# Will this change to a Trainium2 kernel pass its check?

The kernel runs 3 model parts in a row (siglip, confl, internlm) on the 8 cores of one Trainium2 chip. It is written with Tile and Bass and kept as a source tree under src/, which a build step joins into one file. The check builds it, runs it in the instruction-level simulator with the race detector on, and compares the outputs with a reference. The source before the change passes.

## The change

~~~diff
--- a/src/common/consts.py
+++ b/src/common/consts.py
@@ -1,6 +1,7 @@
 from concourse import mybir
 ALU = mybir.AluOpType
 AX = mybir.AxisListType
+EPS = (1e-06, 1e-05)
 def make(nc, a, s):
     p, v = nc.gpsimd, nc.vector
     ident, sel, gsum, selg, perm, fold = (a[n] for n in ("ident", "sel", "gsum", "selg", "perm", "fold"))
@@ -9,6 +10,10 @@
     p.affine_select(ident[:, :], ident[:, :], [[-1, 128]], ALU.is_equal, 0.0, base=0, channel_multiplier=1).then_inc(s.con_pool, 1)
     v.memset(sel[:, :, :], 0.0)
     v.memset(a["ones"][:, :], 1.0)
+    v.memset(a["ones1"][:, :], 1.0)
+    v.memset(a["eps"][:, :, 0:1], 0.0)
+    for i, eps in enumerate(EPS):
+        v.memset(a["eps"][:, i, 1:2], eps)
     v.wait_ge(s.con_pool, 1)
     v.drain()
     v.tensor_copy(a["ident32"][:, :], ident[:, :])
--- a/src/common/own.py
+++ b/src/common/own.py
@@ -1,7 +1,7 @@
 from concourse import mybir
 from src.common import exchange
 from src.common.exchange import ARRIVE
-from src.common.rsqrt import rsqrt
+from src.common.rsqrt import rsqrt1
 ALU = mybir.AluOpType
 BANK = 5
 BIAS = (0, 1, 4, 5, 6, 7)
@@ -13,13 +13,16 @@
     return (a["selh"], a["selgh"]) if k in DIRECT[h] and k in HALVED else (a["sel"], a["selg"])
 def stat(a, h):
     return a.bank[BANK + h][:, 500:502]
+def epsilon(nc, a, h, k, first):
+    nc.tensor.matmul(stat(a, h), a["ones1"][:, :], a["eps"][:, int(k > 0), :], start=first, stop=False, skip_group_check=True)
 def seed(nc, a, s, h, k, W):
     t, ps, direct = nc.tensor, a.f32(BANK + h, W), k in DIRECT[h]
     t.wait_ge(s.own_dve[h], 2 * k + 2)
     t.wait_ge(s.own_act[h], sum(j < k for j in DIRECT[h]))
     if direct:
         t.matmul(ps, a["ident32"][:, :], a["xown"][:, h, 0:W], start=True, stop=False, skip_group_check=True)
-    t.matmul(ps, ones(a, h, k)[1][:, :], a["brow"][:, BIAS[k], 0:W], start=not direct, stop=False, skip_group_check=True)
+    epsilon(nc, a, h, k, not direct)
+    t.matmul(ps, ones(a, h, k)[1][:, :], a["brow"][:, BIAS[k], 0:W], start=False, stop=False, skip_group_check=True)
 def total(nc, a, s, h, k, W):
     t, ps, recv, sel = nc.tensor, a.f32(BANK + h, W), a[f"recv{h}"], ones(a, h, k)[0]
     for u in range(2):
@@ -46,17 +49,15 @@
     v.scalar_tensor_tensor(mv[:, 1:2], mv[:, 0:1], mv[:, 0:1], mv[:, 1:2], ALU.mult, ALU.add).then_inc(s.own_dve[h], 1)
 def average(nc, a, s, h, k):
     nc.tensor.wait_ge(s.own_dve[h], 2 * k + 3)
-    nc.tensor.matmul(stat(a, h), a["gsum"][:, :], a["mv"][:, h, :], start=True, stop=True, skip_group_check=True).then_inc(s.own_pe[h], 1)
-def moments(nc, a, s, h, k, eps):
+    nc.tensor.matmul(stat(a, h), a["gsum"][:, :], a["mv"][:, h, :], start=False, stop=True, skip_group_check=True).then_inc(s.own_pe[h], 1)
+def moments(nc, a, s, h, k):
     v, ps, tot = nc.vector, stat(a, h), a["tot"][:, h, :]
     v.wait_ge(s.own_pe[h], 2 * k + 3)
-    v.tensor_scalar(tot[:, 1:2], ps[:, 1:2], eps, None, ALU.add)
-    v.drain()
-    v.scalar_tensor_tensor(tot[:, 2:3], ps[:, 0:1], ps[:, 0:1], tot[:, 1:2], ALU.mult, ALU.subtract)
-    return ps[:, 0:1], rsqrt(v, tot[:, 2:3], a["nw"][:, h, :, 0:1])
-def normalize(nc, a, s, h, k, W, eps, gain, bias):
+    v.tensor_scalar(tot[:, 2:3], ps[:, 0:1], ps[:, 0:1], ps[:, 1:2], ALU.mult, ALU.subtract)
+    return ps[:, 0:1], rsqrt1(v, tot[:, 2:3], a["nw"][:, h, :])
+def normalize(nc, a, s, h, k, W, gain, bias):
     v, xn, tmp = nc.vector, a[f"xn{h}"][:, 0:W], a[f"tmp{h}"][:, 0:W]
-    mean, r = moments(nc, a, s, h, k, eps)
+    mean, r = moments(nc, a, s, h, k)
     v.scalar_tensor_tensor(tmp, place(a, h, k, W), mean, gain, ALU.subtract, ALU.mult)
     v.drain()
     v.scalar_tensor_tensor(xn, tmp, r, bias, ALU.mult, ALU.add)
--- a/src/common/plan.py
+++ b/src/common/plan.py
@@ -14,12 +14,13 @@
 def constants():
     yield chain(0, 2176, ("ident", BF, 128, 128), ("sel", BF, 128, 2, 32), ("gsum", F, 128, 128), ("selg", BF, 4, 128),
                 ("perm", BF, 128, 128), ("fold", F, 128, 32), ("ident32", F, 128, 128), ("junk", F, 128, 8), ("ones", F, 128, 1))
+    yield chain(208352, 208896, ("ones1", F, 1, 128), ("eps", F, 1, 2, 2))
     yield chain(2176, 11072, ("biasA", BF, 128, 9), ("gainA", F, 128, 9), ("vecS", F, 128, 64),
                 ("vecC", F, 128, 64), ("taps", F, 128, 17), ("brow", BF, 4, 8, 288), ("qkvb", F, 128, 6))
 def owner():
     both = lambda name, dtype, n: ((name + "0", dtype, 128, n), (name + "1", dtype, 128, n))
     yield chain(11072, 22528, ("xown", F, 128, 2, 288), *both("xn", BF, 288), *both("tmp", F, 288),
-                *both("hsend", BF, 288), ("st", F, 128, 2, 6), ("mv", F, 128, 2, 2), ("tot", F, 128, 2, 4), ("nw", F, 128, 2, 2, 4),
+                *both("hsend", BF, 288), ("st", F, 128, 2, 6), ("mv", F, 128, 2, 2), ("tot", F, 128, 2, 4), ("nw", F, 128, 2, 8),
                 *both("y0_", BF, 288), *both("y1_", BF, 256), ("y2", BF, 128, 256),
                 ("selh", BF, 128, 2, 32), ("selgh", BF, 4, 128))
 def exchange():
--- a/src/common/rsqrt.py
+++ b/src/common/rsqrt.py
@@ -1,19 +1,29 @@
 from concourse import mybir
+from concourse.dve_ops import TENSOR_TENSOR_REDUCE
 ALU = mybir.AluOpType
 I32 = mybir.dt.int32
 MAGIC, STEPS = 1593770737, (1.6214944486454441, 1.889883464723885)
+def guess(v, y, nx):
+    v.drain()
+    v.tensor_scalar(y.bitcast(I32), nx.bitcast(I32), -0.5, float(MAGIC - (1 << 30)), ALU.mult, ALU.add)
+def rsqrt1(v, nx, w):
+    y, p, t, u, r = (w[:, i : i + 1] for i in range(5))
+    guess(v, y, nx)
+    v.drain()
+    v.custom_op(TENSOR_TENSOR_REDUCE, out=p, in0=y, in1=y, s0=STEPS[0], s1=nx, accum_out=t)
+    v.drain()
+    v.custom_op(TENSOR_TENSOR_REDUCE, out=r, in0=t, in1=t, s0=STEPS[1], s1=p, accum_out=u)
+    v.drain()
+    v.tensor_scalar(r, y, t, u, ALU.mult, ALU.mult)
+    return r
 def rsqrt(v, nx, w):
     y, a = w[:, 0, :], w[:, 1, :]
-    v.drain()
-    v.tensor_scalar(y.bitcast(I32), nx.bitcast(I32), -0.5, float(MAGIC - (1 << 30)), ALU.mult, ALU.add)
+    guess(v, y, nx)
     for step in STEPS:
         v.drain()
-        if y.shape[1] == 1:
-            v.scalar_tensor_tensor(a, y, y, nx, ALU.mult, ALU.mult)
-        else:
-            v.tensor_tensor(a, y, y, ALU.mult)
-            v.drain()
-            v.tensor_tensor(a, a, nx, ALU.mult)
+        v.tensor_tensor(a, y, y, ALU.mult)
+        v.drain()
+        v.tensor_tensor(a, a, nx, ALU.mult)
         v.drain()
         v.scalar_tensor_tensor(y, a, step, y, ALU.add, ALU.mult)
     return y
--- a/src/confl/chain.py
+++ b/src/confl/chain.py
@@ -1,5 +1,5 @@
 from src.common import own
-from src.confl.config import EPS, W
+from src.confl.config import W
 MOVES = ((0, 0, 256, 0, 0), (1, 0, 32, 0, 256), (1, 32, 224, 1, 0), (2, 0, 64, 1, 224), (2, 64, 192, 2, 0), (3, 0, 96, 2, 192), (3, 96, 160, 3, 0))
 def collect(nc, a, s, h, k, factor, seeded=False):
     seeded or own.seed(nc, a, s, h, k, W)
@@ -15,6 +15,7 @@
     t.wait_ge(s.y_dve, h + 1)
     for g, lo, n, src, first in MOVES:
         i = t.matmul(ps[32 * g : 32 * g + 32, lo : lo + n], a["ident"][:, 32 * src : 32 * src + 32], y[:, first : first + n], start=True, stop=True, skip_group_check=True)
+    own.epsilon(nc, a, h, k, False)
     i.then_inc(s.hand_pe, 1)
     v.wait_ge(s.hand_pe, h + 1)
     v.tensor_copy(x[:, 0:W], ps[:, 0:W])
@@ -24,10 +25,10 @@
     return a["normL"][:, 2 * n, :], a["normL"][:, 2 * n + 1, :]
 def settle(nc, a, s, h, k, n):
     own.average(nc, a, s, h, k)
-    own.normalize(nc, a, s, h, k, W, EPS, *norm(a, n))
+    own.normalize(nc, a, s, h, k, W, *norm(a, n))
 def final(nc, a, s, h, k):
     v, x, tmp, (gain, bias) = nc.vector, own.place(a, h, k, W), a[f"tmp{h}"][:, 0:W], norm(a, 4)
-    mean, r = own.moments(nc, a, s, h, k, EPS)
+    mean, r = own.moments(nc, a, s, h, k)
     v.scalar_tensor_tensor(tmp, x, mean, gain, own.ALU.subtract, own.ALU.mult)
     v.drain()
     v.scalar_tensor_tensor(a[f"y1_{h}"][:, :], tmp, r, bias, own.ALU.mult, own.ALU.add).then_inc(s.y_dve, 1)
--- a/src/internlm/spread.py
+++ b/src/internlm/spread.py
@@ -1,6 +1,6 @@
 from concourse import mybir
 from src.common import exchange
-from src.common.rsqrt import rsqrt
+from src.common.rsqrt import rsqrt1
 from src.internlm.config import EPS
 ALU = mybir.AluOpType
 BANK = 6
@@ -16,7 +16,7 @@
     v, tot, xn = nc.vector, a["tot"][:, 1, :], a["xn1"][:, 0:256]
     v.wait_ge(s.il_pe, 1)
     v.tensor_scalar(tot[:, 1:2], a.f32(BANK, 1), -1.0 / 256, -EPS, ALU.mult, ALU.add)
-    r = rsqrt(v, tot[:, 1:2], a["nw"][:, 1, :, 0:1])
+    r = rsqrt1(v, tot[:, 1:2], a["nw"][:, 1, :])
     v.drain()
     v.tensor_scalar(xn, a["y1_1"][:, :], r, None, ALU.mult)
     v.drain()
--- a/src/prologue.py
+++ b/src/prologue.py
@@ -29,8 +29,8 @@
 def weights(nc, a, s, stream, ins, rows):
     cplan.norm_rows(nc, s, ins, rows)
     nc.sync.wait_ge(s.gat[1], ARRIVE)
+    splan.load_rows(nc, a, s, stream, ins)
     splan.load_rest(nc, a, s, stream, ins)
-    splan.load_rows(nc, a, s, stream, ins)
     cplan.load(nc, a, stream, ins)
     cplan.norms(nc, a, s, rows)
 def later(nc, a, s, stream, ins):
--- a/src/schedule.py
+++ b/src/schedule.py
@@ -30,7 +30,6 @@
     warm(nc, a, 5, 4)
     schain.settle(nc, a, s, 0)
     own.launch(nc, a, s, 0, 0, 288)
-    cplan.load_gated(nc, a, s, ins, pid)
     schain.collect(nc, a, s, 1)
     warm(nc, a, 4, 4)
     schain.settle(nc, a, s, 1)
@@ -38,6 +37,7 @@
     warm(nc, a, 7, 4)
     up_bias = a["vecS"][:, vs.col["b_up"] : vs.col["b_up"] + 4], S("b_up_t")
     sff.up(nc, a, s, stream, 0, up_bias, {})
+    cplan.load_gated(nc, a, s, ins, pid)
     tables.loaded(nc, s, stream)
     tables.expand(nc, a, s, stream, a["taps"])
     cqkv.clear(nc, a, s)
--- a/src/siglip/attn.py
+++ b/src/siglip/attn.py
@@ -8,12 +8,10 @@
     mix = lambda hd, h: a["mixT"][0:DH, hd, h * 256 : h * 256 + 256]
     for sem in (s.qk_dve, s.qk_act, s.v_act, s.v_dve):
         nc.tensor.wait_ge(sem, 2)
-    for load in (plan.BO, plan.BD):
-        nc.tensor.wait_ge(*stream.at(load))
-    nc.vector.wait_ge(s.norm_in, 128)
     half0 = project(nc, a, s, stream, 0)
     attention.run(nc, a, s, 0, q, k, v, mix, lambda hd: a["qkvb"][0:DH, 4 + hd : 5 + hd], DH, 0, 5, {8: half0[0:3], 9: half0[3:6]})
     mlp.down(project(nc, a, s, stream, 1), {})
+    chain.loaded(nc, s, stream)
     chain.collect(nc, a, s, 0)
 def project(nc, a, s, stream, h):
     lhs = lambda m, u: a["mixT"][:, m, h * 256 + u * 128 : h * 256 + u * 128 + 128]
--- a/src/siglip/chain.py
+++ b/src/siglip/chain.py
@@ -1,10 +1,15 @@
 from src.common import own
-from src.siglip.config import EPS, W
+from src.siglip import plan
+from src.siglip.config import W
+def loaded(nc, s, stream):
+    for load in (plan.BO, plan.BD):
+        nc.tensor.wait_ge(*stream.at(load))
+    nc.vector.wait_ge(s.norm_in, 128)
 def collect(nc, a, s, h):
     own.seed(nc, a, s, h, 0, W)
     own.total(nc, a, s, h, 0, W)
     own.update(nc, a, s, h, 0, W)
 def settle(nc, a, s, h):
     own.average(nc, a, s, h, 0)
-    own.normalize(nc, a, s, h, 0, W, EPS, a["normS"][:, 0, :], a["normS"][:, 1, :])
+    own.normalize(nc, a, s, h, 0, W, a["normS"][:, 0, :], a["normS"][:, 1, :])
 
--- a/src/siglip/config.py
+++ b/src/siglip/config.py
@@ -1,5 +1,5 @@
 D, K, W = 1152, 9, 288
 DH, HEADS, QKV = 72, 2, 144
-SCALE, EPS = 0.11785113, 1e-06
+SCALE = 0.11785113
 FF = [128, 128, 128, 128, 26]
 
--- a/src/siglip/entry.py
+++ b/src/siglip/entry.py
@@ -1,6 +1,6 @@
 from concourse import bass, mybir
 from src.common import own
-from src.siglip.config import EPS, W
+from src.siglip.config import W
 ALU = mybir.AluOpType
 def load(nc, a, s, ins, pid):
     for t in range(4):
@@ -11,12 +11,13 @@
     nc.tensor.wait_ge(s.res_in[h], 32)
     for g in range(4):
         i = nc.tensor.matmul(a.f32(h, W)[32 * g : 32 * g + 32, :], a["ident"][r, r], a["x64"][r, W * g : W * g + W], start=True, stop=True, skip_group_check=True)
+    own.epsilon(nc, a, h, -1, True)
     i.then_inc(s.res_pe, 1)
     nc.vector.wait_ge(s.res_pe, h + 1)
     own.rows(nc, a, s, h, a.f32(h, W))
 def settle(nc, a, s, h):
     v = nc.vector
-    mean, r = own.moments(nc, a, s, h, -1, EPS)
+    mean, r = own.moments(nc, a, s, h, -1)
     v.drain()
     v.tensor_scalar(a[f"xn{h}"][:, :], a.f32(h, W), mean, r, ALU.subtract, ALU.mult)
     own.turn(nc, a, s, h, W)
~~~

## Review

The change moves epsilon into PSUM matmuls, adds ones1 and eps tiles at 208352, and shifts waits and loads. What does the whole of src/common/own.py show about seed, total, update, average and the use of the stat columns 500 to 502?

~~~text
$ cat -n src/common/own.py | sed -n '1,80p'
1	from concourse import mybir
2	from src.common import exchange
3	from src.common.exchange import ARRIVE
4	from src.common.rsqrt import rsqrt
5	ALU = mybir.AluOpType
6	BANK = 5
7	BIAS = (0, 1, 4, 5, 6, 7)
8	DIRECT = ((3, 4), (2, 3, 4, 5))
9	HALVED = (2, 5)
10	def place(a, h, k, W):
11	    return a.f32(BANK + h, W) if k in DIRECT[h] else a["xown"][:, h, 0:W]
12	def ones(a, h, k):
13	    return (a["selh"], a["selgh"]) if k in DIRECT[h] and k in HALVED else (a["sel"], a["selg"])
14	def stat(a, h):
15	    return a.bank[BANK + h][:, 500:502]
16	def seed(nc, a, s, h, k, W):
17	    t, ps, direct = nc.tensor, a.f32(BANK + h, W), k in DIRECT[h]
18	    t.wait_ge(s.own_dve[h], 2 * k + 2)
19	    t.wait_ge(s.own_act[h], sum(j < k for j in DIRECT[h]))
20	    if direct:
21	        t.matmul(ps, a["ident32"][:, :], a["xown"][:, h, 0:W], start=True, stop=False, skip_group_check=True)
22	    t.matmul(ps, ones(a, h, k)[1][:, :], a["brow"][:, BIAS[k], 0:W], start=not direct, stop=False, skip_group_check=True)
23	def total(nc, a, s, h, k, W):
24	    t, ps, recv, sel = nc.tensor, a.f32(BANK + h, W), a[f"recv{h}"], ones(a, h, k)[0]
25	    for u in range(2):
26	        t.wait_ge(s.sct[h][u], ARRIVE * (k + 1))
27	        for g in range(4):
28	            i = t.matmul(ps[32 * g : 32 * g + 32, :], sel[:, u, :], recv[:, u, g * W : g * W + W], start=False, stop=u == 1, skip_group_check=True)
29	    i.then_inc(s.own_pe[h], 1)
30	def add(nc, a, s, h, k, W, factor):
31	    v, x = nc.vector, a["xown"][:, h, 0:W]
32	    v.drain()
33	    v.wait_ge(s.own_pe[h], 2 * k + 2)
34	    if k not in DIRECT[h]:
35	        v.scalar_tensor_tensor(x, a.f32(BANK + h, W), factor, x, ALU.mult, ALU.add)
36	        v.drain()
37	def update(nc, a, s, h, k, W, factor=1.0):
38	    add(nc, a, s, h, k, W, factor)
39	    rows(nc, a, s, h, place(a, h, k, W))
40	def rows(nc, a, s, h, x):
41	    v, st, mv = nc.vector, a["st"][:, h, :], a["mv"][:, h, :]
42	    v.bn_stats(st, x)
43	    v.drain()
44	    v.bn_aggr(mv, st)
45	    v.drain()
46	    v.scalar_tensor_tensor(mv[:, 1:2], mv[:, 0:1], mv[:, 0:1], mv[:, 1:2], ALU.mult, ALU.add).then_inc(s.own_dve[h], 1)
47	def average(nc, a, s, h, k):
48	    nc.tensor.wait_ge(s.own_dve[h], 2 * k + 3)
49	    nc.tensor.matmul(stat(a, h), a["gsum"][:, :], a["mv"][:, h, :], start=True, stop=True, skip_group_check=True).then_inc(s.own_pe[h], 1)
50	def moments(nc, a, s, h, k, eps):
51	    v, ps, tot = nc.vector, stat(a, h), a["tot"][:, h, :]
52	    v.wait_ge(s.own_pe[h], 2 * k + 3)
53	    v.tensor_scalar(tot[:, 1:2], ps[:, 1:2], eps, None, ALU.add)
54	    v.drain()
55	    v.scalar_tensor_tensor(tot[:, 2:3], ps[:, 0:1], ps[:, 0:1], tot[:, 1:2], ALU.mult, ALU.subtract)
56	    return ps[:, 0:1], rsqrt(v, tot[:, 2:3], a["nw"][:, h, :, 0:1])
57	def normalize(nc, a, s, h, k, W, eps, gain, bias):
58	    v, xn, tmp = nc.vector, a[f"xn{h}"][:, 0:W], a[f"tmp{h}"][:, 0:W]
59	    mean, r = moments(nc, a, s, h, k, eps)
60	    v.scalar_tensor_tensor(tmp, place(a, h, k, W), mean, gain, ALU.subtract, ALU.mult)
61	    v.drain()
62	    v.scalar_tensor_tensor(xn, tmp, r, bias, ALU.mult, ALU.add)
63	    turn(nc, a, s, h, W)
64	def turn(nc, a, s, h, W):
65	    v, xn, K = nc.vector, a[f"xn{h}"][:, 0:W], W // 32
66	    v.drain()
67	    v.transpose(a[f"hsend{h}"][:, 0:W].rearrange("p (c t) -> p c t", c=K), xn.rearrange("p (q c) -> p c q", c=K)).then_inc(s.own_dve[h], 1)
68	def save(nc, a, s, h, k, W):
69	    nc.scalar.wait_ge(s.own_dve[h], 2 * k + 4)
70	    nc.scalar.copy(a["xown"][:, h, 0:W], place(a, h, k, W)).then_inc(s.own_act[h], 1)
71	def launch(nc, a, s, h, k, W, hold=True):
72	    nc.gpsimd.wait_ge(s.own_dve[h], 2 * k + 4)
73	    exchange.gather(nc, s, a[f"hall{h}"][:, :, 0:W], a[f"hsend{h}"][:, 0:W], s.gat[h])
74	    if hold:
75	        nc.gpsimd.wait_ge(s.gat[h], ARRIVE * (k + 2))
~~~

own.py lines 14-49 show that seed, total and average share one PSUM bank BANK + h, with the old average starting its own region. Which pages say what the start flag of a matmul does to the rest of a PSUM bank?

~~~text
$ grep -rnE 'zero.region|has_written|pending.zero|start=True|start flag|2 ?KB|accumulation group|skip_group_check' docs
(library or docs, not printed)
~~~

The grep answered with docs/trainium-docs/memories/02-psum.md lines 105-173 (a start clears written-bits over one bank by quadrants touched). Open hazards: a start in banks 5 or 6 between epsilon and average, moved waits. In which order does schedule.py issue seed, warm, settle, launch and the handoff?

~~~text
$ cat -n src/schedule.py | sed -n '1,80p'
1	from concourse import mybir
2	from src import prologue
3	from src.common import outputs, own, plan, vectors
4	from src.common.arena import Arena
5	from src.common.sems import Sems
6	from src.common.stream import Stream
7	from src.common.warm import table, warm
8	from src.confl import attn, chain, conv, ff, tables
9	from src.confl import plan as cplan
10	from src.confl import qkv as cqkv
11	from src.internlm import keys, mix, scores, spread
12	from src.internlm import qkv as iqkv
13	from src.siglip import attn as sattn
14	from src.siglip import chain as schain
15	from src.siglip import ff as sff
16	from src.siglip import start
17	ACT = mybir.ActivationFunctionType
18	BF = mybir.dt.bfloat16
19	def blocks(nc, a, s, stream, ins, pid, vs, vc, vt, full):
20	    S, C = (lambda n: a["vecS"][:, vs.col[n] :]), (lambda n: a["vecC"][:, vc.col[n] :])
21	    C1 = lambda n: C(n)[:, 0:1]
22	    key = lambda c: keys.chunk(nc, a, s, stream, c, (4, 7))
23	    got = lambda h, k, factor, seeded=False: chain.collect(nc, a, s, h, k, factor, seeded)
24	    take = lambda h: chain.handover(nc, a, s, h, 1, 288)
25	    go = lambda h, k, n: chain.settle(nc, a, s, h, k, n)
26	    out = lambda h, k: own.launch(nc, a, s, h, k, 256)
27	    keep = lambda h, k: own.save(nc, a, s, h, k, 256)
28	    sattn.run(nc, a, s, stream)
29	    table(nc, a, ACT.Gelu_apprx_tanh, 0)
30	    warm(nc, a, 5, 4)
31	    schain.settle(nc, a, s, 0)
32	    own.launch(nc, a, s, 0, 0, 288)
33	    cplan.load_gated(nc, a, s, ins, pid)
34	    schain.collect(nc, a, s, 1)
35	    warm(nc, a, 4, 4)
36	    schain.settle(nc, a, s, 1)
37	    own.launch(nc, a, s, 1, 0, 288)
38	    warm(nc, a, 7, 4)
39	    up_bias = a["vecS"][:, vs.col["b_up"] : vs.col["b_up"] + 4], S("b_up_t")
40	    sff.up(nc, a, s, stream, 0, up_bias, {})
41	    tables.loaded(nc, s, stream)
42	    tables.expand(nc, a, s, stream, a["taps"])
43	    cqkv.clear(nc, a, s)
44	    sff.down(nc, a, s, stream, 0, {})
45	    sff.up(nc, a, s, stream, 1, up_bias, {3: lambda: take(0), 4: lambda: go(0, 1, 0)})
46	    sff.down(nc, a, s, stream, 1, {1: lambda: out(0, 1)})
47	    table(nc, a, ACT.Silu, 1)
48	    tables.turn(nc, a, s)
49	    warm(nc, a, 3, 4)
50	    up1 = lambda h, hooks: ff.up(nc, a, s, stream, h, "f1", 10 + 4 * h, 3, C("b_f1up"), cplan.F1UP, hooks)
51	    down1 = lambda h, hooks: ff.down(nc, a, s, stream, h, "f1", 10 + 4 * h, (24 + 4 * h, 16 + 4 * h, 8), cplan.F1DOWN, hooks)
52	    up1(0, {2: lambda: take(1), 3: lambda: go(1, 1, 0)})
53	    down1(0, {0: lambda: out(1, 1)})
54	    nc.tensor.wait_ge(s.tab_dve, 3)
55	    key(0)
56	    nc.tensor.wait_ge(s.up_act, 14)
57	    warm(nc, a, 4, 0)
58	    up1(1, {2: lambda: got(0, 2, 0.5), 3: lambda: go(0, 2, 1)})
59	    own.launch(nc, a, s, 0, 2, 256, False)
60	    down1(1, {})
61	    own.seed(nc, a, s, 1, 2, 256)
62	    nc.tensor.wait_ge(s.kt_act, 2)
63	    warm(nc, a, 5, 4)
64	    cqkv.project(nc, a, s, stream, 0, 4, (24, 8), C1, {0: lambda: got(1, 2, 0.5, True), 1: lambda: go(1, 2, 1)})
65	    out(1, 2)
66	    cqkv.rotate(nc, a, s, 0)
67	    warm(nc, a, 12, 5)
68	    cqkv.project(nc, a, s, stream, 1, 4, (24, 8), C1)
69	    table(nc, a, ACT.Exp, 2)
70	    cqkv.rotate(nc, a, s, 1)
71	    keep(1, 2)
72	    for h in range(2):
73	        outputs.send(nc, s, full[0], a[f"y0_{h}"][:, :], h, s.yout0)
74	    attn.run(nc, a, s, stream, 8, 4, (32, 24, 8), 3)
75	    table(nc, a, ACT.Sigmoid, 3)
76	    go(0, 3, 2)
77	    out(0, 3)
78	    key(1)
79	    keep(0, 3)
80	    got(1, 3, 1.0, True)
~~~

schedule.py lines 28-46 show the two hooks take and go inside sff.up. src/common/plan.py is where the change puts ones1 and eps at 208352 and reshapes nw. Which tensors does plan.py place near 208352 to 208896 and near the owner chain ending at 22528?

~~~text
$ cat -n src/common/plan.py | sed -n '1,58p'
1	from concourse import mybir
2	BF, F = mybir.dt.bfloat16, mybir.dt.float32
3	SLAB = 208896
4	def chain(o, end, *items):
5	    out = {}
6	    for name, dtype, *shape in items:
7	        n = 4 if dtype == F else 2
8	        for s in shape[1:]:
9	            n *= s
10	        out[name] = (o, shape, dtype)
11	        o += -(-n // 32) * 32
12	    assert o <= end, (items[0][0], o, end)
13	    return out
14	def constants():
15	    yield chain(0, 2176, ("ident", BF, 128, 128), ("sel", BF, 128, 2, 32), ("gsum", F, 128, 128), ("selg", BF, 4, 128),
16	                ("perm", BF, 128, 128), ("fold", F, 128, 32), ("ident32", F, 128, 128), ("junk", F, 128, 8), ("ones", F, 128, 1))
17	    yield chain(2176, 11072, ("biasA", BF, 128, 9), ("gainA", F, 128, 9), ("vecS", F, 128, 64),
18	                ("vecC", F, 128, 64), ("taps", F, 128, 17), ("brow", BF, 4, 8, 288), ("qkvb", F, 128, 6))
19	def owner():
20	    both = lambda name, dtype, n: ((name + "0", dtype, 128, n), (name + "1", dtype, 128, n))
21	    yield chain(11072, 22528, ("xown", F, 128, 2, 288), *both("xn", BF, 288), *both("tmp", F, 288),
22	                *both("hsend", BF, 288), ("st", F, 128, 2, 6), ("mv", F, 128, 2, 2), ("tot", F, 128, 2, 4), ("nw", F, 128, 2, 2, 4),
23	                *both("y0_", BF, 288), *both("y1_", BF, 256), ("y2", BF, 128, 256),
24	                ("selh", BF, 128, 2, 32), ("selgh", BF, 4, 128))
25	def exchange():
26	    both = lambda name, *shape: ((name + "0", BF, *shape), (name + "1", BF, *shape))
27	    yield chain(22528, 55296, *both("hall", 128, 8, 288), *both("part", 128, 2, 1152), *both("recv", 128, 2, 1152), *both("hid", 128, 5, 256))
28	    yield chain(50176, 55296, ("y2all", BF, 128, 8, 256))
29	    yield chain(31744, 40960, ("h1", BF, 128, 9, 512))
30	    yield chain(50176, 55296, ("x64", BF, 64, 1152))
31	def scratch():
32	    yield chain(55296, 67776, ("qT", BF, 128, 2, 512), ("kT", BF, 128, 2, 512), ("V", BF, 128, 4, 144), ("P", BF, 128, 3, 512),
33	                ("PT", BF, 128, 2, 512), ("mixT", BF, 128, 2, 512), ("sm", F, 128, 4, 4))
34	    yield chain(55296, 67776, ("rowS", BF, 1, 5632))
35	    yield chain(67776, 86272, ("cs", BF, 128, 2, 4, 32), ("cexp", BF, 128, 8, 128), ("cosT", BF, 128, 512), ("sinT", BF, 128, 512),
36	                ("swap", BF, 128, 128), ("diag", BF, 128, 15, 128), ("uT", BF, 128, 526), ("qraw", BF, 128, 512), ("kraw", BF, 128, 512),
37	                ("vraw", BF, 128, 2, 256), ("rt", F, 128, 2, 256), ("sig", F, 128, 2, 256), ("cst", F, 128, 4, 6), ("cmv", F, 128, 4, 2),
38	                ("csq", F, 128, 2, 4), ("ctot", F, 128, 2, 4), ("cstall", F, 128, 8, 8), ("cn", BF, 128, 4, 128))
39	    yield chain(68288, 70336, ("inverse", BF, 128, 3, 128))
40	    yield chain(67776, 86272, ("it1", F, 128, 256), ("it2", F, 128, 128), ("rot", F, 128, 128), ("prod", F, 128, 256), ("vT", BF, 128, 128),
41	                ("vN", BF, 128, 128), ("qI", BF, 128, 128, 2), ("sT", F, 128, 256), ("im", F, 128, 4), ("isum", F, 128, 8),
42	                ("iP", F, 128, 2, 128), ("iPb", BF, 128, 2, 128), ("idiag", BF, 128, 2, 128), ("iPT", BF, 128, 128, 2), ("mixI", BF, 128, 256))
43	def weights():
44	    yield chain(86272, 94464, ("normS", BF, 128, 2, 288), ("normL", BF, 128, 10, 256))
45	    yield chain(94880, 128480, ("sw_qkv", BF, 128, 3, 9, 144), ("sw_o", BF, 128, 2, 1152), ("sw_up", BF, 128, 9, 538), ("sw_down", BF, 128, 5, 1152))
46	    yield chain(94464, 102656, ("v0", BF, 128, 32, 128))
47	    yield chain(102656, 110848, ("v1", BF, 128, 32, 128))
48	    yield chain(112096, 128480, ("v2", BF, 128, 32, 128), ("v3", BF, 128, 32, 128))
49	    yield chain(128480, 175584, ("cw_f1up", BF, 128, 8, 512), ("cw_f1down", BF, 128, 4, 1024), ("cw_qkv", BF, 128, 3, 8, 128), ("cw_o", BF, 128, 1, 1024),
50	                ("cw_pw1", BF, 128, 2, 8, 128), ("cw_pw2", BF, 128, 1, 1024), ("cw_f2up", BF, 128, 8, 512), ("cw_f2down", BF, 128, 4, 1024))
51	    yield chain(128480, 144864, ("iw_qkv", BF, 128, 16, 512))
52	    yield chain(144864, 153056, ("iw_o", BF, 128, 2, 2048))
53	    yield chain(175584, SLAB, ("kTc", BF, 128, 128, 128))
54	    yield chain(191968, 208352, ("rowT", BF, 1, 2048), ("sg_qkv", BF, 128, 3, 9, 144))
55	    yield chain(175584, 191968, ("rowC", BF, 1, 4096))
56	def tables():
57	    for part in (constants, owner, exchange, scratch, weights):
58	        yield from part()
~~~

plan.py puts kTc at 175584 with 128*128*2 = 32768 bytes, ending at 208352, so ones1 (512) and eps (32) fill 208352 to 208896. rsqrt1 depends on a custom vector operation that the printed source has not shown before. Where does lib/concourse define TENSOR_TENSOR_REDUCE?

~~~text
$ grep -rnE TENSOR_TENSOR_REDUCE lib/concourse
(library or docs, not printed)
~~~

TENSOR_TENSOR_REDUCE sits at lib/concourse/dve_ops.py line 54. What does that definition say about accumulation start s0, factor s1 and output?

~~~text
$ cat -n lib/concourse/dve_ops.py | sed -n '20,84p'
(library or docs, not printed)
~~~

dve_ops.py lines 53-66 define out as in0*in1*c1 and the accumulator as c0 plus its sum, as rsqrt1 needs. The change removes the waits for BO, BD and norm_in before attention.run and puts them before collect of half 0. What do src/siglip/attn.py lines read in project, and which of its reads need those loads?

~~~text
$ grep -rnE . src/siglip/attn.py
1:from src.common import attention, mlp
2:from src.siglip import chain, plan
3:from src.siglip.config import D, DH
4:def run(nc, a, s, stream):
5:    q = lambda hd, t: a["qT"][:, hd, t * 128 : t * 128 + 128]
6:    k = lambda hd: a["kT"][:, hd, :]
7:    v = lambda c, hd: a["V"][:, c, hd * DH : hd * DH + DH]
8:    mix = lambda hd, h: a["mixT"][0:DH, hd, h * 256 : h * 256 + 256]
9:    for sem in (s.qk_dve, s.qk_act, s.v_act, s.v_dve):
10:        nc.tensor.wait_ge(sem, 2)
11:    for load in (plan.BO, plan.BD):
12:        nc.tensor.wait_ge(*stream.at(load))
13:    nc.vector.wait_ge(s.norm_in, 128)
14:    half0 = project(nc, a, s, stream, 0)
15:    attention.run(nc, a, s, 0, q, k, v, mix, lambda hd: a["qkvb"][0:DH, 4 + hd : 5 + hd], DH, 0, 5, {8: half0[0:3], 9: half0[3:6]})
16:    mlp.down(project(nc, a, s, stream, 1), {})
17:    chain.collect(nc, a, s, 0)
18:def project(nc, a, s, stream, h):
19:    lhs = lambda m, u: a["mixT"][:, m, h * 256 + u * 128 : h * 256 + u * 128 + 128]
20:    ready = [(s.at_x, 2 * h + 1), (s.at_x, 2 * h + 2)]
21:    return mlp.steps(nc, a, s, h, (6 * h, 2 * h, 4 * h), D, lhs, [128, 128], a["sw_o"], ready, stream.at(plan.WO), (1, 2, 4, 5))
~~~

The handover in src/confl/chain.py gets an epsilon without start, which needs cleared bits in its own bank. Into which bank do its MOVES matmuls go, and what precedes them?

~~~text
$ grep -rnE . src/confl/chain.py
1:from src.common import own
2:from src.confl.config import EPS, W
3:MOVES = ((0, 0, 256, 0, 0), (1, 0, 32, 0, 256), (1, 32, 224, 1, 0), (2, 0, 64, 1, 224), (2, 64, 192, 2, 0), (3, 0, 96, 2, 192), (3, 96, 160, 3, 0))
4:def collect(nc, a, s, h, k, factor, seeded=False):
5:    seeded or own.seed(nc, a, s, h, k, W)
6:    own.total(nc, a, s, h, k, W)
7:    own.update(nc, a, s, h, k, W, factor)
8:def handover(nc, a, s, h, k, Ws):
9:    v, t, x, y, ps = nc.vector, nc.tensor, a["xown"][:, h, :], a[f"y0_{h}"], a.f32(own.BANK + h, Ws)
10:    own.seed(nc, a, s, h, k, Ws)
11:    own.total(nc, a, s, h, k, Ws)
12:    v.drain()
13:    v.wait_ge(s.own_pe[h], 2 * k + 2)
14:    v.tensor_tensor(y[:, :], ps, x[:, 0:Ws], own.ALU.add).then_inc(s.y_dve, 1)
15:    t.wait_ge(s.y_dve, h + 1)
16:    for g, lo, n, src, first in MOVES:
17:        i = t.matmul(ps[32 * g : 32 * g + 32, lo : lo + n], a["ident"][:, 32 * src : 32 * src + 32], y[:, first : first + n], start=True, stop=True, skip_group_check=True)
18:    i.then_inc(s.hand_pe, 1)
19:    v.wait_ge(s.hand_pe, h + 1)
20:    v.tensor_copy(x[:, 0:W], ps[:, 0:W])
21:    v.drain()
22:    own.rows(nc, a, s, h, x[:, 0:W])
23:def norm(a, n):
24:    return a["normL"][:, 2 * n, :], a["normL"][:, 2 * n + 1, :]
25:def settle(nc, a, s, h, k, n):
26:    own.average(nc, a, s, h, k)
27:    own.normalize(nc, a, s, h, k, W, EPS, *norm(a, n))
28:def final(nc, a, s, h, k):
29:    v, x, tmp, (gain, bias) = nc.vector, own.place(a, h, k, W), a[f"tmp{h}"][:, 0:W], norm(a, 4)
30:    mean, r = own.moments(nc, a, s, h, k, EPS)
31:    v.scalar_tensor_tensor(tmp, x, mean, gain, own.ALU.subtract, own.ALU.mult)
32:    v.drain()
33:    v.scalar_tensor_tensor(a[f"y1_{h}"][:, :], tmp, r, bias, own.ALU.mult, own.ALU.add).then_inc(s.y_dve, 1)
~~~

chain.py lines 16-17 start every quadrant of the own bank. The bank use of attention.run is still unread. Which banks do the lines of src/common/attention.py write?

~~~text
$ grep -rnE . src/common/attention.py
1:from concourse import mybir
2:from src.common.warm import warm
3:ALU = mybir.AluOpType
4:ACT = mybir.ActivationFunctionType
5:AX = mybir.AxisListType
6:COMBOS = 8
7:SCORES = (0, 1, 3)
8:PV = ((2, 2), (4, 7))
9:def score(nc, a, s, n, i, q, k):
10:    if n + i > 2:
11:        nc.tensor.wait_ge(s.at_e, n + i - 2)
12:    nc.tensor.matmul(a.f32(SCORES[i % 3]), q(i % 2, i // 2), k(i % 2), start=True, stop=True).then_inc(s.at_s, 1)
13:def peak(nc, a, s, n, i):
14:    nc.vector.wait_ge(s.at_s, n + i + 1)
15:    nc.vector.tensor_reduce(a["sm"][:, i % 4, 0:1], a.f32(SCORES[i % 3]), AX.X, ALU.max, negate=True).then_inc(s.at_m, 1)
16:def power(nc, a, s, n, i):
17:    sm = a["sm"][:, i % 4, :]
18:    nc.scalar.wait_ge(s.at_m, n + i + 1)
19:    if n + i > 2:
20:        nc.scalar.wait_ge(s.at_t, n + i - 2)
21:    nc.scalar.activation(a["P"][:, i % 3, :], a.f32(SCORES[i % 3]), ACT.Exp, bias=sm[:, 0:1], accum_out=sm[:, 1:2]).then_inc(s.at_e, 1)
22:def scale(nc, a, s, n, i):
23:    sm, last = a["sm"][:, i % 4, :], i == COMBOS - 1
24:    nc.vector.wait_ge(s.at_e, n + i + 1)
25:    nc.vector.reciprocal(sm[:, 2:3], sm[:, 1:2]).then_inc(s.at_r, 1)
26:    eng = nc.vector if last else nc.gpsimd
27:    if last:
28:        eng.drain()
29:        eng.wait_ge(s.at_p, n + i)
30:    else:
31:        eng.wait_ge(s.at_r, n + i + 1)
32:    if n + i > 2:
33:        eng.wait_ge(s.at_t, n + i - 2)
34:    eng.tensor_scalar(a["inverse"][:, i % 3, :], a["ident"][:, :], sm[:, 2:3], None, ALU.mult).then_inc(s.at_p, 1)
35:def turn(nc, a, s, n, i):
36:    t, P, ps = nc.tensor, a["P"][:, i % 3, :], a.f32(5 + i % 2)
37:    t.wait_ge(s.at_p, n + i + 1)
38:    if n + i > 1:
39:        t.wait_ge(s.at_c, n + i - 1)
40:    for c in range(4):
(89 lines in all)
~~~

attention.py lines 36-40 use bank 5 + i % 2 for transposes, and the rest after line 40 is unread. Which banks and start flags do its remaining lines use, and where does it run the hooks?

~~~text
$ cat -n src/common/attention.py | sed -n '40,89p'
40	    for c in range(4):
41	        x = t.matmul(ps[:, c * 128 : c * 128 + 128], P[:, c * 128 : c * 128 + 128], a["inverse"][:, i % 3, :], start=True, stop=True, skip_group_check=True)
42	    x.then_inc(s.at_t, 1)
43	def keep(nc, a, s, n, i):
44	    nc.scalar.wait_ge(s.at_t, n + i + 1)
45	    if n + i > 1:
46	        nc.scalar.wait_ge(s.at_v, n + i - 1)
47	    nc.scalar.copy(a["PT"][:, i % 2, :], a.f32(5 + i % 2)).then_inc(s.at_c, 1)
48	def region(a, i, dh, rows):
49	    lo, col = rows * (i % 2), 0 if rows or i // 4 else 256 * (i % 2)
50	    return a.bank[PV[i // 4][i % 2]][lo : lo + dh, col : col + 256]
51	def weigh(nc, a, s, n, i, v, dh, rows):
52	    nc.tensor.wait_ge(s.at_c, n + i + 1)
53	    c0 = (i // 2 % 2) * 128
54	    po = region(a, i, dh, rows)[:, c0 : c0 + 128]
55	    for c in range(4):
56	        x = nc.tensor.matmul(po, v(c, i % 2), a["PT"][:, i % 2, c * 128 : c * 128 + 128], start=c == 0, stop=c == 3, skip_group_check=True)
57	    x.then_inc(s.at_v, 1)
58	def out(nc, a, s, n, i, mix, bias, dh, rows):
59	    nc.vector.wait_ge(s.at_v, n + max(i, 3) + 1)
60	    nc.vector.tensor_scalar(mix(i % 2, i // 4), region(a, i, dh, rows), bias(i % 2), None, ALU.add).then_inc(s.at_x, 1)
61	def run(nc, a, s, n, q, k, v, mix, bias, dh, rows, idle, between):
62	    score(nc, a, s, n, 0, q, k)
63	    peak(nc, a, s, n, 0)
64	    power(nc, a, s, n, 0)
65	    for i in (1, 2):
66	        score(nc, a, s, n, i, q, k)
67	        peak(nc, a, s, n, i)
68	    warm(nc, a, idle, PV[0][0])
69	    for i in range(COMBOS + 2):
70	        if i + 1 < COMBOS:
71	            power(nc, a, s, n, i + 1)
72	        if i < COMBOS:
73	            scale(nc, a, s, n, i)
74	        if i == 6:
75	            for j in (2, 3):
76	                out(nc, a, s, n, j, mix, bias, dh, rows)
77	        if i + 3 < COMBOS:
78	            score(nc, a, s, n, i + 3, q, k)
79	            peak(nc, a, s, n, i + 3)
80	        if 0 < i <= COMBOS:
81	            keep(nc, a, s, n, i - 1)
82	        if i > 1:
83	            weigh(nc, a, s, n, i - 2, v, dh, rows)
84	            if i > COMBOS - 1:
85	                out(nc, a, s, n, i - 2, mix, bias, dh, rows)
86	        if i < COMBOS:
87	            turn(nc, a, s, n, i)
88	        for step in between.get(i, ()):
89	            step()
~~~

In schedule.py lines 45, 52, 58 and 64, hooks place a total and its average inside an up or a projection. What do the lines of src/common/mlp.py hold for banks, hooks, engines and exchanges?

~~~text
$ cat -n src/common/mlp.py | sed -n '1,55p'
1	from concourse import mybir
2	from src.common import exchange, tokens
3	from src.common.exchange import ARRIVE
4	ACT = mybir.ActivationFunctionType
5	def up(nc, a, s, h, n, K, w, sizes, func, bias, arrived, loaded, hooks):
6	    t, hall, hid = nc.tensor, a[f"hall{h}"], a[f"hid{h}"]
7	    t.wait_ge(s.gat[h], ARRIVE * arrived)
8	    t.wait_ge(*loaded)
9	    for m, rows in enumerate(sizes):
10	        ps = a.f32((n + m) % 2, 256)
11	        if n + m > 1:
12	            t.wait_ge(s.up_act, n + m - 1)
13	        for c in range(K):
14	            i = t.matmul(ps[0:rows, :], w(c, m), tokens.half(hall, c), start=c == 0, stop=c == K - 1)
15	        i.then_inc(s.up_pe, 1)
16	        nc.scalar.wait_ge(s.up_pe, n + m + 1)
17	        nc.scalar.activation(hid[0:rows, m, :], ps[0:rows, :], func, bias=bias(m)[0:rows, 0:1]).then_inc(s.up_act, 1)
18	        hooks.get(m, lambda: None)()
19	def pieces(D):
20	    return [(u, lo, min(512, D - lo)) for u in range(2) for lo in range(0, D, 512)]
21	def steps(nc, a, s, h, n, D, lhs, sizes, w, ready, loaded, dve=(), later=None):
22	    t, part, count = nc.tensor, a[f"part{h}"], len(pieces(D)) // 2
23	    def copied(q):
24	        mine = sum(p in dve for p in range(q))
25	        return n[1] + q - mine, n[2] + mine
26	    def step(q, u, lo, cols):
27	        if q == 0:
28	            t.wait_ge(*loaded)
29	            t.wait_ge(s.dn_act, n[1])
30	            t.wait_ge(s.dn_dve, n[2])
31	        ps, on_dve = a.f32(2 + q % 2, cols), q in dve
32	        if q > 1:
33	            before = copied(q - 1)
34	            t.wait_ge(*((s.dn_dve, before[1]) if q - 2 in dve else (s.dn_act, before[0])))
35	        for m, rows in enumerate(sizes):
36	            if q == 0 or (u == 1 and lo == 0):
37	                t.wait_ge(*ready[m] if q == 0 else ready[-1])
38	            i = t.matmul(ps, lhs(m, u), w[0:rows, m, lo : lo + cols], start=m == 0, stop=m == len(sizes) - 1)
39	        i.then_inc(s.dn_pe, 1)
40	        eng = nc.vector if on_dve else nc.scalar
41	        eng.wait_ge(s.dn_pe, n[0] + q + 1)
42	        out = part[:, u, lo : lo + cols]
43	        (eng.tensor_copy(out, ps) if on_dve else eng.copy(out, ps)).then_inc(s.dn_dve if on_dve else s.dn_act, 1)
44	        if q % count == count - 1:
45	            send = lambda: scatter(nc, a, s, h, u, D, copied(q + 1))
46	            send() if later is None else later.append(send)
47	    return [lambda q=q, p=p: step(q, *p) for q, p in enumerate(pieces(D))]
48	def down(todo, hooks):
49	    for q, step in enumerate(todo):
50	        step()
51	        hooks.get(q, lambda: None)()
52	def scatter(nc, a, s, h, u, D, copies):
53	    nc.gpsimd.wait_ge(s.dn_act, copies[0])
54	    nc.gpsimd.wait_ge(s.dn_dve, copies[1])
55	    exchange.scatter(nc, s, a[f"recv{h}"][:, u : u + 1, 0:D], a[f"part{h}"][:, u : u + 1, 0:D], s.sct[h][u])
~~~

In mlp.py, up writes banks 0 and 1 and steps writes banks 2 and 3. One hazard is still open: in the handover the epsilon writes columns 500 to 502 while vector line 20 of chain.py reads the same bank below column 256. Which documents speak of two engines in one PSUM bank at the same time?

~~~text
$ grep -rnE '(same|one) (PSUM )?bank.*(race|collision|fatal|engine|concurren|simultaneous)|bank (collision|conflict)' docs
(library or docs, not printed)
~~~

The last grep answered that 02-psum.md lines 11 and 187 and 02-tile.md line 303 name tensor writes beside vector reads in one bank and quadrant a collision; no printed line shows whether the simulator's detector models it. Does the check report the handover pair?

## Verdict

1. The change seeds epsilon in PSUM columns 500:502, adds rsqrt1, and moves loads and waits.
2. Memory: kTc ends at 175584+32768=208352, where ones1 begins; nw keeps 64 bytes. Closed.
3. Accumulation: seed and entry start the bank, and each handover quadrant starts in MOVES. Apart from those of the handover itself, printed matmuls between total and average use banks 0-4. The cqkv.project body was not read, so its banks stay open.
4. Old readers of stat: seed waits own_dve 2k+2, the turn of k-1. Closed.
5. rsqrt1: dve_ops.py lines 53-66 match the formula, with drains between. Closed.
6. Loads: BO, BD and norm_in are waited on before collect; WO has its own wait in mlp.steps. Closed there.
7. Handover: before, average wrote the stat columns only after own_dve reported rows done. Now epsilon follows MOVES on tensor, but hand_pe is incremented by i, the last MOVES matmul. The vector copy of ps columns 0:256 may therefore run beside the epsilon write in the same bank and all quadrants. Bytes differ, yet the PSUM pages call that pair a collision. The wait max(i, 3) in attention.py line 59 likely avoids the same pairing.
8. This weighs most; whether the detector works by bank stays open, and a reported race is likely.

Forecast: data race.

## The check

~~~text
tile_stack_siglip_confl_internlm.py: 41 modules, 1513 lines
E   concourse.bass_interp.WorkerRaceCondition: Worker process crashed during simulation: 4 (exit code 1), 5 (exit code 1), 6 (exit code 1), 7 (exit code 1)
E   Worker 4 raised bass_rust.PsumBankConflict: PSUM bank conflict (core 3): DVE READ(bank5) and the earlier PE WRITE(bank5) both use PSUM bank 5, partitions 0-31, and nothing orders them: the earlier instruction is PE instruction #528 and engine DVE is only synchronized with PE instructions through #527. Two engines may not access one 2048-byte PSUM bank within the same 32-partition quadrant at the same time, reads included and whether or not their bytes overlap (here partitions 0-127 on PE and 0-127 on DVE): the bank is one single-ported RAM per partition and the hardware does not arbitrate. On trn2 the NEFF runs to completion and NRT reports TRAINIUM_NC_ERROR_TYPE_PSUM_COLLISION (NRT_EXEC_COMPLETED_WITH_ERR, code 1004), a colliding read can return corrupted data and a colliding Activation or DVE write is mostly dropped; measured for every pairing of a PE write, an Activation read or write and a DVE read or write in one block, clean across quadrants and across banks. Order the two with a semaphore wait, or put them on different banks. (neuron-cc's scheduler fences such pairs, in a 
E   Prior Instruction I-1416 :  PE Matmult out=[dt.float32@bank5_set+500:[[512, 128], [1, 2]]] in=[dt.float32@timed_kernel/eps_104_set+2:[[4, 1], [1, 2]], dt.float32@timed_kernel/ones1_103_set:[[128, 1], [1, 128]]] start_tensor_calc=False stop_tensor_calc=False tile_size=(32, 128) tile_position=(0, 0)  layer=timed_kernel
E   Current Instruction I-1418 : DVE TensorCopy wait:S[hand_pe]>=1 out=[dt.float32@timed_kernel/xown_112_set:[[576, 128], [1, 256]]] in=[dt.float32@bank5_set:[[512, 128], [1, 256]]]  layer=timed_kernel
E   Prior WRITE AP: PhysicalAccessPattern(ap=[[512, 128], [1, 2]], offset=500, dtype=dt.float32, dynamic_ap_info=None, memref='bank5', memsetref='bank5_set', shape_register=None, bass_ap=None)
E   Current READ AP: PhysicalAccessPattern(ap=[[512, 128], [1, 256]], offset=0, dtype=dt.float32, dynamic_ap_info=None, memref='bank5', memsetref='bank5_set', shape_register=None, bass_ap=None)
E   Prior Instruction Traceback:
E     File "test_sim_stack_siglip_confl_internlm.py", line 1161, in test_tile_stack_siglip_confl_internlm
E       _rtest()
E     File "test_sim_stack_siglip_confl_internlm.py", line 867, in test_tile_stack_siglip_confl_internlm
E       _ret = tile_stack_siglip_confl_internlm_kernel(tc, ins, outs)
E     File "src/main.py:6, in tile_stack_siglip_confl_internlm_kernel
E       schedule__run(tc, ins, outs)
E     File "src/schedule.py:168, in schedule__run
E       schedule__blocks(nc, a, s, stream, ins, pid, vs, vc, vt, full)
E     File "src/schedule.py:45, in schedule__blocks
E       siglip_ff__up(nc, a, s, stream, 1, up_bias, {3: lambda: take(0), 4: lambda: go(0, 1, 0)})
E     File "src/siglip/ff.py:9, in siglip_ff__up
E       common_mlp__up(nc, a, s, h, 5 * h, siglip_config__K, w, siglip_config__FF, siglip_ff__ACT.Gelu_apprx_tanh, lambda m: bias[0][:, m : m + 1] if m < 4 else bias[1][:, 0:1], 2, stream.at(siglip_plan__UP), hooks)
E     File "src/common/mlp.py:18, in common_mlp__up
E       hooks.get(m, lambda: None)()
E     File "src/schedule.py:45, in <lambda>
E       siglip_ff__up(nc, a, s, stream, 1, up_bias, {3: lambda: take(0), 4: lambda: go(0, 1, 0)})
E     File "src/schedule.py:24, in <lambda>
E       take = lambda h: confl_chain__handover(nc, a, s, h, 1, 288)
E     File "src/confl/chain.py:18, in confl_chain__handover
E       common_own__epsilon(nc, a, h, k, False)
E     File "src/common/own.py:17, in common_own__epsilon
E       nc.tensor.matmul(common_own__stat(a, h), a["ones1"][:, :], a["eps"][:, int(k > 0), :], start=first, stop=False, skip_group_check=True)
E   Current Instruction Traceback:
E     File "test_sim_stack_siglip_confl_internlm.py", line 1161, in test_tile_stack_siglip_confl_internlm
E       _rtest()
E     File "test_sim_stack_siglip_confl_internlm.py", line 867, in test_tile_stack_siglip_confl_internlm
E       _ret = tile_stack_siglip_confl_internlm_kernel(tc, ins, outs)
E     File "src/main.py:6, in tile_stack_siglip_confl_internlm_kernel
E       schedule__run(tc, ins, outs)
E     File "src/schedule.py:168, in schedule__run
E       schedule__blocks(nc, a, s, stream, ins, pid, vs, vc, vt, full)
E     File "src/schedule.py:45, in schedule__blocks
E       siglip_ff__up(nc, a, s, stream, 1, up_bias, {3: lambda: take(0), 4: lambda: go(0, 1, 0)})
...
E       take = lambda h: confl_chain__handover(nc, a, s, h, 1, 288)
E     File "src/confl/chain.py:21, in confl_chain__handover
E       v.tensor_copy(x[:, 0:confl_config__W], ps[:, 0:confl_config__W])
E   (The other workers' errors are in this exception's `raised`, and on stderr.)
1 failed
~~~

## Finding the cause

The run answered that the detector works by bank: it reports PsumBankConflict on bank 5, the epsilon matmul against the vector copy waiting on hand_pe. Where in src does the changed kernel call epsilon or increment and wait on hand_pe, so that every such pair is seen?

~~~text
$ grep -rnE 'epsilon|hand_pe|skip_group_check=True\)$' src
src/internlm/mix.py:10:    t.matmul(ps, a["vN"][:, :], a["idiag"][:, :, :].rearrange("p g b -> p (g b)"), start=True, stop=False, skip_group_check=True)
src/internlm/mix.py:15:        x = t.matmul(out[:, b, :], a[f"v{part}"][:, c, :], a["iPT"][:, b, :], start=False, stop=b == B - 1, skip_group_check=True)
src/internlm/mix.py:40:    t.matmul(ps, a["perm"][:, :], a["y1_1"][:, :], start=True, stop=False, skip_group_check=True)
src/internlm/mix.py:45:            x = t.matmul(ps[rows, :], a["sel"][:, z, :], recv[:, (2 * g + z) * 256 : (2 * g + z) * 256 + 256], start=False, stop=z == 1, skip_group_check=True)
src/internlm/scores.py:15:                x = t.matmul(fresh(a)[:, g : g + 1], a["prod"][:, g * B : g * B + B], a["ones"][:, 0:1], start=True, stop=True, skip_group_check=True)
src/internlm/scores.py:17:        x = t.matmul(out[:, b, :], a["kTc"][:, b, :], a["qI"][:, b, :], start=b == 0, stop=b == B - 1, skip_group_check=True)
src/common/warm.py:4:        nc.tensor.matmul(a.f32(bank), a["ident"][:, :], zeros, start=True, stop=True, skip_group_check=True)
src/common/vectors.py:20:        t.matmul(ps, a["ident"][:, :], a["sel"][:, 0, 16:17].broadcast_to([128, vec.w]), start=True, stop=True, skip_group_check=True)
src/common/vectors.py:23:        x = t.matmul(ps[p : p + n, w : w + 1], row[:, lo : lo + (n - 1) * k + 1 : k], one, start=True, stop=True, skip_group_check=True)
src/common/own.py:16:def epsilon(nc, a, h, k, first):
src/common/own.py:17:    nc.tensor.matmul(stat(a, h), a["ones1"][:, :], a["eps"][:, int(k > 0), :], start=first, stop=False, skip_group_check=True)
src/common/own.py:23:        t.matmul(ps, a["ident32"][:, :], a["xown"][:, h, 0:W], start=True, stop=False, skip_group_check=True)
src/common/own.py:24:    epsilon(nc, a, h, k, not direct)
src/common/own.py:25:    t.matmul(ps, ones(a, h, k)[1][:, :], a["brow"][:, BIAS[k], 0:W], start=False, stop=False, skip_group_check=True)
src/common/own.py:31:            i = t.matmul(ps[32 * g : 32 * g + 32, :], sel[:, u, :], recv[:, u, g * W : g * W + W], start=False, stop=u == 1, skip_group_check=True)
src/common/attention.py:41:        x = t.matmul(ps[:, c * 128 : c * 128 + 128], P[:, c * 128 : c * 128 + 128], a["inverse"][:, i % 3, :], start=True, stop=True, skip_group_check=True)
src/common/attention.py:56:        x = nc.tensor.matmul(po, v(c, i % 2), a["PT"][:, i % 2, c * 128 : c * 128 + 128], start=c == 0, stop=c == 3, skip_group_check=True)
src/common/sems.py:7:fold_pe fold_w fold_k hand_pe y_dve""".split()
src/confl/chain.py:17:        i = t.matmul(ps[32 * g : 32 * g + 32, lo : lo + n], a["ident"][:, 32 * src : 32 * src + 32], y[:, first : first + n], start=True, stop=True, skip_group_check=True)
src/confl/chain.py:18:    own.epsilon(nc, a, h, k, False)
src/confl/chain.py:19:    i.then_inc(s.hand_pe, 1)
src/confl/chain.py:20:    v.wait_ge(s.hand_pe, h + 1)
src/siglip/qkv.py:21:            x = t.matmul(out, w[:, part, c, hd * DH : hd * DH + DH], bias[:, c : c + 1], start=c == 0, stop=c == K - 1, skip_group_check=True)
src/siglip/qkv.py:46:            x = t.matmul(ps, w[:, i, c, hd * DH : hd * DH + DH], tokens.half(hall, c), start=c == 0, stop=c == K - 1, skip_group_check=True)
src/siglip/entry.py:13:        i = nc.tensor.matmul(a.f32(h, W)[32 * g : 32 * g + 32, :], a["ident"][r, r], a["x64"][r, W * g : W * g + W], start=True, stop=True, skip_group_check=True)
src/siglip/entry.py:14:    own.epsilon(nc, a, h, -1, True)
~~~

Do the messages in check.log name bank 5 alone, or another conflict or error kind as well?

~~~text
$ grep -rnE 'PsumBankConflict|RaceCondition|SemaphoreRace|raised |Error' check.log
309:E   concourse.bass_interp.WorkerRaceCondition: Worker process crashed during simulation: 4 (exit code 1), 5 (exit code 1), 6 (exit code 1), 7 (exit code 1)
310:E   Worker 4 raised bass_rust.PsumBankConflict: PSUM bank conflict (core 3): DVE READ(bank5) and the earlier PE WRITE(bank5) both use PSUM bank 5, partitions 0-31, and nothing orders them: the earlier instruction is PE instruction #528 and engine DVE is only synchronized with PE instructions through #527. Two engin
~~~

How do the lines of the changed handover stand from the seed to the rows?

~~~text
$ cat -n src/confl/chain.py | sed -n '1,34p'
1	from src.common import own
2	from src.confl.config import W
3	MOVES = ((0, 0, 256, 0, 0), (1, 0, 32, 0, 256), (1, 32, 224, 1, 0), (2, 0, 64, 1, 224), (2, 64, 192, 2, 0), (3, 0, 96, 2, 192), (3, 96, 160, 3, 0))
4	def collect(nc, a, s, h, k, factor, seeded=False):
5	    seeded or own.seed(nc, a, s, h, k, W)
6	    own.total(nc, a, s, h, k, W)
7	    own.update(nc, a, s, h, k, W, factor)
8	def handover(nc, a, s, h, k, Ws):
9	    v, t, x, y, ps = nc.vector, nc.tensor, a["xown"][:, h, :], a[f"y0_{h}"], a.f32(own.BANK + h, Ws)
10	    own.seed(nc, a, s, h, k, Ws)
11	    own.total(nc, a, s, h, k, Ws)
12	    v.drain()
13	    v.wait_ge(s.own_pe[h], 2 * k + 2)
14	    v.tensor_tensor(y[:, :], ps, x[:, 0:Ws], own.ALU.add).then_inc(s.y_dve, 1)
15	    t.wait_ge(s.y_dve, h + 1)
16	    for g, lo, n, src, first in MOVES:
17	        i = t.matmul(ps[32 * g : 32 * g + 32, lo : lo + n], a["ident"][:, 32 * src : 32 * src + 32], y[:, first : first + n], start=True, stop=True, skip_group_check=True)
18	    own.epsilon(nc, a, h, k, False)
19	    i.then_inc(s.hand_pe, 1)
20	    v.wait_ge(s.hand_pe, h + 1)
21	    v.tensor_copy(x[:, 0:W], ps[:, 0:W])
22	    v.drain()
23	    own.rows(nc, a, s, h, x[:, 0:W])
24	def norm(a, n):
25	    return a["normL"][:, 2 * n, :], a["normL"][:, 2 * n + 1, :]
26	def settle(nc, a, s, h, k, n):
27	    own.average(nc, a, s, h, k)
28	    own.normalize(nc, a, s, h, k, W, *norm(a, n))
29	def final(nc, a, s, h, k):
30	    v, x, tmp, (gain, bias) = nc.vector, own.place(a, h, k, W), a[f"tmp{h}"][:, 0:W], norm(a, 4)
31	    mean, r = own.moments(nc, a, s, h, k)
32	    v.scalar_tensor_tensor(tmp, x, mean, gain, own.ALU.subtract, own.ALU.mult)
33	    v.drain()
34	    v.scalar_tensor_tensor(a[f"y1_{h}"][:, :], tmp, r, bias, own.ALU.mult, own.ALU.add).then_inc(s.y_dve, 1)
~~~

chain.py lines 16-21 answer the question: epsilon stands between the MOVES loop and the increment, which is still attached to i. The one conflict message that the grep of check.log printed names bank 5. With the increment placed on the epsilon matmul, does the vector copy stay ordered after it, and does the rest of the kernel pass?

The detector names PE instruction 528, the epsilon matmul into bank 5 columns 500:502, against the vector copy of columns 0:256 in chain.py line 21, which is synchronized with PE instructions through 527 only. In handover the change inserted own.epsilon at line 18 after the MOVES loop, but line 19 still attaches the hand_pe increment to i, the last MOVES matmul. When i finishes, line 20 lets vector read the bank while tensor may still write epsilon there. The bytes are disjoint, but one bank and quadrant admits one engine at a time. Previously average wrote these columns after own_dve had reported the row statistics. The increment belongs on the epsilon matmul, which follows MOVES on the same engine.

~~~diff
--- a/src/common/own.py
+++ b/src/common/own.py
@@ -14,7 +14,7 @@
 def stat(a, h):
     return a.bank[BANK + h][:, 500:502]
 def epsilon(nc, a, h, k, first):
-    nc.tensor.matmul(stat(a, h), a["ones1"][:, :], a["eps"][:, int(k > 0), :], start=first, stop=False, skip_group_check=True)
+    return nc.tensor.matmul(stat(a, h), a["ones1"][:, :], a["eps"][:, int(k > 0), :], start=first, stop=False, skip_group_check=True)
 def seed(nc, a, s, h, k, W):
     t, ps, direct = nc.tensor, a.f32(BANK + h, W), k in DIRECT[h]
     t.wait_ge(s.own_dve[h], 2 * k + 2)
--- a/src/confl/chain.py
+++ b/src/confl/chain.py
@@ -14,9 +14,8 @@
     v.tensor_tensor(y[:, :], ps, x[:, 0:Ws], own.ALU.add).then_inc(s.y_dve, 1)
     t.wait_ge(s.y_dve, h + 1)
     for g, lo, n, src, first in MOVES:
-        i = t.matmul(ps[32 * g : 32 * g + 32, lo : lo + n], a["ident"][:, 32 * src : 32 * src + 32], y[:, first : first + n], start=True, stop=True, skip_group_check=True)
-    own.epsilon(nc, a, h, k, False)
-    i.then_inc(s.hand_pe, 1)
+        t.matmul(ps[32 * g : 32 * g + 32, lo : lo + n], a["ident"][:, 32 * src : 32 * src + 32], y[:, first : first + n], start=True, stop=True, skip_group_check=True)
+    own.epsilon(nc, a, h, k, False).then_inc(s.hand_pe, 1)
     v.wait_ge(s.hand_pe, h + 1)
     v.tensor_copy(x[:, 0:W], ps[:, 0:W])
     v.drain()
~~~

The bank 5 conflict in handover should disappear, since hand_pe now rises after the epsilon matmul, and the same should hold for bank 6 in the second half. The count of hand_pe stays one per handover. The kernel likely passes, with outputs matching the reference.

~~~text
tile_stack_siglip_confl_internlm.py: 41 modules, 1512 lines
Relative error of output 0 in the simulator: 3.650e-03
Relative error of output 1 in the simulator: 4.978e-03
Relative error of output 2 in the simulator: 6.475e-03
1 passed
~~~

The fix was run again with one part left out at a time (lines of the changed kernel):
- src/common/own.py:17: needed; without it: E   AttributeError: 'NoneType' object has no attribute 'then_inc'
- src/confl/chain.py:17: needed; without it: E   concourse.bass_interp.WorkerRaceCondition: Worker process crashed during simulation: 1 (exit code 1), 3 (exit code 1), 5 (exit code 1), 7 (exit code 1)

## Why

In handover in src/confl/chain.py, the change issued own.epsilon after the MOVES matmuls but left the hand_pe increment on i, the last of those matmuls. The vector copy of columns 0:256 waits on hand_pe, so nothing ordered it after the epsilon write to columns 500:502 of bank 5. The run reported PsumBankConflict: PE instruction #528, with DVE synchronized only through #527. With the increment on the epsilon matmul, the kernel passed; with the src/confl/chain.py part of that fix left out, WorkerRaceCondition returned.

In the source before the change and in the version that passed, hand_pe was incremented by the last bank write that handover issued before the copy; in the version that failed, one more write to that bank followed the incrementing matmul.

Read before the verdict: src/common/own.py:1-80, src/schedule.py:1-80, src/common/plan.py:1-58, lib/concourse/dve_ops.py:20-84, src/common/attention.py:40-89, src/common/mlp.py:1-55.
